# Will this change to a Trainium2 kernel pass its check?

The kernel runs 3 model parts in a row (gpt2xl, stablelm, starcoder3) on the 8 cores of one Trainium2 chip. It is written with Tile and Bass and kept as a source tree under src/, which a build step joins into one file. The check builds it, runs it in the instruction-level simulator with the race detector on, and compares the outputs with a reference. The source before the change passes.

## The change

~~~diff
--- a/src/common/consts.py
+++ b/src/common/consts.py
@@ -12,6 +12,7 @@
     g.affine_select(m.mask_kq, m.mask_kq, [[1, 128]], ALU.is_ge, NEVER, base=0, channel_multiplier=-1)
     g.memset(m.ones, 1.0)
     g.memset(m.minus_half, -0.5)
+    g.memset(m.zeros, 0.0)
     m.nc.scalar.activation(m.warm, m.minus_half, mybir.ActivationFunctionType.Exp)
 def rows(queue, stage, vector, at, n):
     full = n // 128
--- a/src/common/tables.py
+++ b/src/common/tables.py
@@ -9,6 +9,7 @@
     m.cols2 = p("cols2", "K", 1280, [128, 80], F32)
     m.pick = p("pick", "K", 4032, [128, 112])
     m.minus_half = p("minus_half", "K", 1792, [128, 1], F32)
+    m.zeros = p("zeros", "K", 1600, [128, 64])
     m.warm = p("warm", "K", 2304, [128, 1], F32)
     m.stage2 = p("stage2", "H", 768, [80, 128])
     m.silu_free = [(), ()]
--- /dev/null
+++ b/src/common/warm.py
@@ -0,0 +1,8 @@
+def keep(m, s, bank, n, *ready):
+    m.pe.wait(*ready, *bank.freed)
+    rhs = m.zeros.unsqueeze(1).to_broadcast([128, 8, 64])
+    for _ in range(n):
+        inst = m.nc.tensor.matmul(bank.f32, m.ident, rhs, start=True, stop=True)
+    m.pe.tick(inst)
+    s.last(m.pe, m.ident, m.zeros, bank.f32)
+
--- a/src/gpt2xl/front.py
+++ b/src/gpt2xl/front.py
@@ -1,4 +1,4 @@
-from src.common import consts
+from src.common import consts, warm
 from src.common.lines import section
 from src.gpt2xl import config as c
 from src.gpt2xl import loads, norm1, pads, qkv, vectors
@@ -35,7 +35,11 @@
                 if b == 5:
                     loads.big(m, s, centred[5])
             elif step[0] == "T":
+                if b == 0:
+                    warm.keep(m, s, m.bank[7], 8, scaled[0])
                 turned[b], xhat_free[b] = norm1.turn(m, s, b, centred[b], g_a)
+                if b < 3:
+                    warm.keep(m, s, m.bank[7], 8)
             else:
                 bank, used = m.bank[4 + used % 4], used + 1
                 if step[0] == "V":
--- a/src/schedule.py
+++ b/src/schedule.py
@@ -1,4 +1,4 @@
-from src.common import consts, exchange
+from src.common import consts, exchange, warm
 from src.common.lines import section
 from src.common.stream import tiled
 from src.gpt2xl import attention, down, exchanges, finish, front, loads, norm2, pads, project, up, vectors
@@ -117,21 +117,29 @@
 def starcoder3(m, x):
     ready = stablelm_down(m, x)
     with section(m, "project3") as s:
+        warm.keep(m, s, m.bank[7], 4)
         h3 = enter3.turn(m, s, ready, m.bank[0])
+        warm.keep(m, s, m.bank[7], 7)
         project3.run(m, s, h3, m.bank[1])
     project3.scatter(m, x)
     down2.scatter(m, x, 1)
     with section(m, "finish2") as s:
+        warm.keep(m, s, m.bank[7], 8)
         down2.finish(m, s, m.bank[2:6])
+        warm.keep(m, s, m.bank[7], 12)
     down2.send(m, x)
     with section(m, "attend3") as s:
         ready = rotary3.run(m, s, m.bank[0])
         past, new = m.bank[1:3], m.bank[3]
         views, marks = scores3.raw(m, s, ready, past, new)
         m.sp.wait(marks[1])
+        warm.keep(m, s, m.bank[7], 3)
         mark = scores3.minus_max(m, s, views, marks, new, past, m.bank[0])
+        warm.keep(m, s, m.bank[7], 2)
         marks = scores3.exponentials(m, s, views, mark, new, past)
+        warm.keep(m, s, m.bank[7], 6)
         values3.run(m, s, marks, m.bank[4], m.bank[5])
+        warm.keep(m, s, m.bank[7], 18)
     down2.store(m)
     values3.gather(m, x)
     with section(m, "output3") as s:
~~~

## Review

The change adds a tile m.zeros at offset 1600 of a region "K" and matmuls into bank 7 on the tensor engine. This look at src/schedule.py asks in which order the sections run and which of them name bank 7.

~~~text
$ cat -n src/schedule.py | sed -n '1,80p'
1	from src.common import consts, exchange
2	from src.common.lines import section
3	from src.common.stream import tiled
4	from src.gpt2xl import attention, down, exchanges, finish, front, loads, norm2, pads, project, up, vectors
5	from src.gpt2xl import config as c1
6	from src.stablelm import config as c2
7	from src.stablelm import down as down2
8	from src.stablelm import enter as enter2
9	from src.stablelm import hidden as hidden2
10	from src.starcoder3 import constants as constants3
11	from src.starcoder3 import enter as enter3
12	from src.starcoder3 import keys as keys3
13	from src.starcoder3 import output as output3
14	from src.starcoder3 import project as project3
15	from src.starcoder3 import rotary as rotary3
16	from src.starcoder3 import scores as scores3
17	from src.starcoder3 import values as values3
18	def weights(m, s, names, *after):
19	    for dst, name in names:
20	        m.stream.load(s, dst, tiled(dst, m.ins[name]), *after)
21	def prologue(m):
22	    front.start(m)
23	    vectors.first(m)
24	    consts.make(m)
25	    scratch = m.mixT.rearrange("p k t -> p (k t)")
26	    consts.pick(m, scratch[:, 0:128].rearrange("p (r a) -> p r a", r=8))
27	    constants3.pick8(m, scratch[0:64, 128:192].rearrange("p (r a) -> p r a", r=8))
28	    constants3.make(m)
29	    pads.first(m)
30	def gpt2xl_attention(m):
31	    front.run(m)
32	    with section(m, "own") as s:
33	        rows = loads.owned(m, s)
34	        keys3.load(m, s, m.Kn, "k_past")
35	        weights(m, s, [(m.wg, "stablelm_w_gate"), (m.wu, "stablelm_w_up")])
36	        constants3.signed_sine(m, s)
37	        pads.later(m, s)
38	        consts.turned(m, s, m.stage1c, m.cols1, 30, 33, m.bank[6])
39	        staged = consts.turned(m, s, m.stage2, m.cols2, 0, 80, m.bank[7])
40	        project.residual(m, s, staged, rows)
41	def gpt2xl_middle(m, x):
42	    state = ({}, {}, {})
43	    attention.run_a(m, state)
44	    exchanges.scatter_mix(m, x, 0)
45	    attention.run_b(m, state)
46	    exchanges.scatter_mix(m, x, 1)
47	    with section(m, "project") as s:
48	        rowd = loads.bias_down(m, s)
49	        mixT = project.turned(m, s, m.bank[0:2])
50	        pads.repeated(m, s)
51	        mark = project.multiply(m, s, mixT, m.bank[2:6])
52	        ready = norm2.run(m, s, mark, m.bank[6:8] + m.bank[0:2])
53	        norm2.with_bias(m, s, (rowd,), ready)
54	    exchanges.gather_h2(m, x)
55	    with section(m, "keys") as s:
56	        keys3.turn(m, s, m.bank[2:6])
57	    with section(m, "up0") as s:
58	        up.run(m, s, 0, m.bank[0:4], lambda mark: (weights(m, s, [(m.wd2, "stablelm_w_down")], mark), keys3.load(m, s, m.V3, "v_past")))
59	    with section(m, "up1") as s:
60	        up.run(m, s, 1, m.bank[0:4])
61	def block(m, x, b, banks, before=None):
62	    with section(m, f"down{b}") as s:
63	        if before:
64	            before(s)
65	        down.run(m, s, b, banks)
66	    exchanges.scatter_part(m, x, b)
67	def gpt2xl_down(m, x):
68	    low, high = m.bank[0:4], m.bank[4:8]
69	    for b in range(3):
70	        block(m, x, b, (high, low)[b % 2])
71	    centred = {}
72	    def sums(s):
73	        mark = finish.run(m, s, (0, 1), low, c2.STATS, enter2.statistics(m, s))
74	        centred[0] = enter2.centre(m, s, mark)
75	    block(m, x, 3, low, sums)
76	    with section(m, "turn2") as s:
77	        enter2.turn(m, s, centred[0], m.bank[0])
78	    enter2.gather(m, x)
79	    enter3.gather_residual(m, x)
80	    exchanges.send_y0(m, x, 0)
~~~

This look at the second half of src/schedule.py asks what follows starcoder3 and which banks are handed to its sections there.

~~~text
$ cat -n src/schedule.py | sed -n '81,151p'
81	    block(m, x, 4, high)
82	    exchanges.store_y0(m, 0)
83	    block(m, x, 5, low)
84	def stablelm_up(m, x):
85	    with section(m, "hidden_a") as s:
86	        for f in range(3):
87	            hidden2.run(m, s, f, m.bank[4 + 2 * (f % 2):6 + 2 * (f % 2)])
88	    with section(m, "finish_b") as s:
89	        finish.run(m, s, (2, 3, 4, 5), m.bank[0:4], c1.CHUNKS)
90	    exchanges.send_y0(m, x, 1)
91	    with section(m, "hidden_b") as s:
92	        names = ((m.w3[:, :, 0:384], "w_q"), (m.w3[:, :, 384:416], "w_k"), (m.w3[:, :, 416:448], "w_v"))
93	        weights(m, s, [(t, "starcoder3_" + name) for t, name in names])
94	        m.stream.load(s, m.b3, [(m.b3[:, a:a + n], m.ins["starcoder3_" + name][None, :]) for a, name, n in ((0, "b_q", 384), (384, "b_k", 32), (416, "b_v", 32))])
95	        m.stream.load(s, m.bo3, [(m.bo3, m.ins["starcoder3_b_o"][None, :])])
96	        for f in range(3, c2.FT):
97	            hidden2.run(m, s, f, m.bank[4 + 2 * (f % 2):6 + 2 * (f % 2)])
98	        down2.pad(m, s)
99	def stablelm_down(m, x):
100	    for n in range(4):
101	        with section(m, f"down2_{n}") as s:
102	            if not n:
103	                weights(m, s, [(m.wo3, "starcoder3_w_o")])
104	            down2.chunk(m, s, 0, n, m.bank[n])
105	        enter3.gather_parts(m, x, n)
106	    down2.scatter(m, x, 0)
107	    with section(m, "rows3") as s:
108	        for n in range(2):
109	            down2.chunk(m, s, 1, n, m.bank[4 + n])
110	        mark = enter3.rows(m, s, m.bank[0:4])
111	        m.sp.wait(mark)
112	        ready = enter3.centre(m, s, mark)
113	        for n in range(2, 4):
114	            down2.chunk(m, s, 1, n, m.bank[4 + n])
115	    exchanges.store_y0(m, 1)
116	    return ready
117	def starcoder3(m, x):
118	    ready = stablelm_down(m, x)
119	    with section(m, "project3") as s:
120	        h3 = enter3.turn(m, s, ready, m.bank[0])
121	        project3.run(m, s, h3, m.bank[1])
122	    project3.scatter(m, x)
123	    down2.scatter(m, x, 1)
124	    with section(m, "finish2") as s:
125	        down2.finish(m, s, m.bank[2:6])
126	    down2.send(m, x)
127	    with section(m, "attend3") as s:
128	        ready = rotary3.run(m, s, m.bank[0])
129	        past, new = m.bank[1:3], m.bank[3]
130	        views, marks = scores3.raw(m, s, ready, past, new)
131	        m.sp.wait(marks[1])
132	        mark = scores3.minus_max(m, s, views, marks, new, past, m.bank[0])
133	        marks = scores3.exponentials(m, s, views, mark, new, past)
134	        values3.run(m, s, marks, m.bank[4], m.bank[5])
135	    down2.store(m)
136	    values3.gather(m, x)
137	    with section(m, "output3") as s:
138	        output3.run(m, s, m.bank[6])
139	    output3.send(m, x)
140	def phase(m, sems, outs, *stages):
141	    with exchange.opened(m, outs, sems) as cc:
142	        x = exchange.Phase(m, cc)
143	        for stage in stages:
144	            stage(m, x)
145	        assert x.used == sems
146	def run(m):
147	    prologue(m)
148	    gpt2xl_attention(m)
149	    phase(m, 8, [m.mixown, m.mix24, *m.h2T], gpt2xl_middle)
150	    phase(m, 11, [*m.recv, m.h1T, m.y0odd, *m.y0all], gpt2xl_down, stablelm_up)
151	    phase(m, 19, [*m.p16, *m.p8, *m.recv2, m.q72, m.kn, m.vn, m.mixall, m.y1all, m.y2all], starcoder3)
~~~

src/schedule.py lines 113-114 give bank 7 to down2.chunk before project3; lines 39 and 52 use it too. This look at src/common/lines.py asks what last, tick and wait do to order instructions on the banks.

~~~text
$ cat -n src/common/lines.py | sed -n '1,48p'
1	from contextlib import contextmanager
2	class Line:
3	    def __init__(self, m, name, engine, step=1):
4	        self.name, self.e, self.sem, self.step = name, engine, m.tc.alloc_semaphore("line_" + name), step
5	        self.n, self.seen, self.part = 0, {}, None
6	    def tick(self, inst):
7	        inst.then_inc(self.sem, self.step)
8	        self.n += self.step
9	        return self, self.n, self.part
10	    def wait(self, *marks):
11	        for mark in marks:
12	            if mark is None or mark[2] != self.part or self.seen.get(mark[0].name, 0) >= mark[1]:
13	                continue
14	            self.seen[mark[0].name] = mark[1]
15	            self.e.wait_ge(mark[0].sem, mark[1])
16	    def mark(self):
17	        return self, self.n, self.part
18	    def settle(self):
19	        self.wait(self.mark())
20	class Section:
21	    def __init__(self, m, serial):
22	        self.m, self.ends, self.serial = m, {}, serial
23	    def last(self, line, *tensors):
24	        for t in tensors:
25	            name = t.tensor.name
26	            self.ends.setdefault(name, [self.m.arena.whole[name], {}])[1][line.name] = (line, line.n)
27	    def fill(self, done):
28	        for t, by in self.ends.values():
29	            for line, n in by.values():
30	                done.setdefault((line.sem, n), []).append(t)
31	        for line in self.m.lines:
32	            if line.n:
33	                done.setdefault((line.sem, line.n), [])
34	@contextmanager
35	def section(m, name):
36	    done, s = {}, Section(m, m.sections)
37	    m.sections += 1
38	    for line in m.lines:
39	        line.n, line.seen, line.part = 0, {}, s.serial
40	    with m.tc.tile_critical(name=name, done=done):
41	        yield s
42	        s.fill(done)
43	def make(m):
44	    nc = m.nc
45	    m.sections = 0
46	    m.pe, m.act, m.dve, m.pool, m.sp = (
47	        Line(m, n, e) for n, e in (("pe", nc.tensor), ("act", nc.scalar), ("dve", nc.vector), ("pool", nc.gpsimd), ("sp", nc.sync)))
48	    m.lines = [m.pe, m.act, m.dve, m.pool, m.sp]
~~~

src/schedule.py lines 108-109 hand banks 4 and 5 first, and lines 113-114 hand banks 6 and 7. This look at src/common/arena.py asks how regions such as "K" are placed and how bank.freed is set.

~~~text
$ cat -n src/common/arena.py | sed -n '1,36p'
1	from concourse import mybir
2	BF16, F32 = mybir.dt.bfloat16, mybir.dt.float32
3	P = 128
4	SLAB = 212_800
5	ZONE = dict(
6	    A=0,
7	    B=41_600,
8	    C=84_800,
9	    D=129_856,
10	    E=149_824,
11	    F=166_720,
12	    G=186_688,
13	    H=202_112,
14	    K=208_512,
15	)
16	class Bank:
17	    def __init__(self, nc, n):
18	        self.f32 = nc.alloc_psum_tensor(f"bank{n}", [P, 512], F32)[:]
19	        self.bf16 = self.f32.bitcast(BF16)
20	        self.freed = ()
21	class Arena:
22	    def __init__(self, nc):
23	        self.nc = nc
24	        self.base = (nc.sbuf_base + 31) // 32 * 32
25	        self.slab = nc.alloc_sbuf_tensor("slab", [P, SLAB], mybir.dt.uint8)
26	        self.bank = [Bank(nc, n) for n in range(8)]
27	        self.whole = {b.f32.tensor.name: b.f32 for b in self.bank}
28	    def place(self, name, zone, at, shape, dtype=BF16):
29	        size = 4 if dtype == F32 else 2
30	        for n in shape[1:]:
31	            size *= n
32	        start = ZONE[zone] + at
33	        assert start % 32 == 0 and start + size <= SLAB, (name, start, size)
34	        t = self.nc.alloc_sbuf_tensor_at(name, list(shape), dtype, offset=self.base + start)[:]
35	        self.whole[t.tensor.name] = t
36	        return t
~~~

The offset 1600 of region K matters for the new tile. This grep over src asks which tiles are placed in region K, and at which offsets and shapes.

~~~text
$ grep -rnE '"K"' src
src/starcoder3/plan.py:42:    m.mv3 = p("mv3", "K", 2272, [24, 4], F32)
src/starcoder3/plan.py:43:    m.cosb = p("cosb", "K", 3040, [72, 64])
src/starcoder3/plan.py:44:    m.sinb = p("sinb", "K", 3168, [72, 64])
src/starcoder3/plan.py:45:    m.ss = p("ss", "K", 3296, [72, 2, 64], F32)
src/starcoder3/plan.py:46:    m.st3 = p("st3", "K", 1952, [24, 6, 6], F32)
src/starcoder3/plan.py:47:    m.pick8 = p("pick8", "K", 3808, [64, 24])
src/starcoder3/plan.py:48:    m.mask3 = p("mask3", "K", 3872, [3, 2, 3, 12])
src/common/tables.py:4:    m.ident = p("ident", "K", 0, [128, 128])
src/common/tables.py:5:    m.mask_qk = p("mask_qk", "K", 256, [128, 128])
src/common/tables.py:6:    m.mask_kq = p("mask_kq", "K", 512, [128, 128])
src/common/tables.py:7:    m.ones = p("ones", "K", 768, [128, 128])
src/common/tables.py:8:    m.cols1 = p("cols1", "K", 1024, [128, 64], F32)
src/common/tables.py:9:    m.cols2 = p("cols2", "K", 1280, [128, 80], F32)
src/common/tables.py:10:    m.pick = p("pick", "K", 4032, [128, 112])
src/common/tables.py:11:    m.minus_half = p("minus_half", "K", 1792, [128, 1], F32)
src/common/tables.py:12:    m.warm = p("warm", "K", 2304, [128, 1], F32)
src/gpt2xl/front.py:21:        w["K"] = loads.heads(m, s, m.wk, "w_k")
src/gpt2xl/plan.py:36:    m.st = [p(f"st{i}", "K", at, [128, 4, 6], F32) for i, at in enumerate((2304, 2112))]
src/gpt2xl/plan.py:37:    m.mv = [p(f"mv{i}", "K", at, [128, 4], F32) for i, at in enumerate((2400, 2208))]
src/gpt2xl/plan.py:38:    m.mx = p("mx", "K", 1760, [128, 3, 2], F32)
src/gpt2xl/plan.py:39:    m.negm = p("negm", "K", 2432, [128, c.SLOTS, c.BLOCKS])
src/gpt2xl/plan.py:40:    m.rinv = [p(f"rinv{i}", "K", at, [128, 3], F32) for i, at in enumerate((2496, 2240))]
src/gpt2xl/plan.py:41:    m.bv = p("bv", "K", 2528, [128, 256])
src/stablelm/plan.py:17:    m.st2 = p("st2", "K", 1824, [96, 5, 6], F32)
src/stablelm/plan.py:18:    m.mv2 = p("mv2", "K", 2272, [96, 4], F32)
~~~

With region K at 208512, zeros would cover K bytes 1600 to 1728: cols2 ends at 1280 + 80 × 4 = 1600 and mx starts at 1760. The change also edits src/common/consts.py, where the zeros are written with g.memset. This look asks which engine g is, and what marks or waits follow the constants.

~~~text
$ cat -n src/common/consts.py | sed -n '1,41p'
1	from concourse import mybir
2	from src.common.arena import BF16, F32
3	ALU = mybir.AluOpType
4	NEVER = -1e30
5	def make(m):
6	    g = m.nc.gpsimd
7	    g.memset(m.ident, 1.0)
8	    g.affine_select(m.ident, m.ident, [[-1, 128]], ALU.is_equal, 0.0, base=0, channel_multiplier=1)
9	    g.memset(m.mask_qk, 0.0)
10	    g.affine_select(m.mask_qk, m.mask_qk, [[-1, 128]], ALU.is_ge, NEVER, base=0, channel_multiplier=1)
11	    g.memset(m.mask_kq, 0.0)
12	    g.affine_select(m.mask_kq, m.mask_kq, [[1, 128]], ALU.is_ge, NEVER, base=0, channel_multiplier=-1)
13	    g.memset(m.ones, 1.0)
14	    g.memset(m.minus_half, -0.5)
15	    m.nc.scalar.activation(m.warm, m.minus_half, mybir.ActivationFunctionType.Exp)
16	def rows(queue, stage, vector, at, n):
17	    full = n // 128
18	    queue.dma_start(stage[at:at + full, :], vector[0:full * 128].rearrange("(r c) -> r c", c=128))
19	    if n % 128:
20	        queue.dma_start(stage[at + full:at + full + 1, 0:n % 128], vector[full * 128:n][None, :])
21	def columns(m, stage, cols, n, bank):
22	    nc = m.nc
23	    nc.tensor.transpose(m.bank[bank].bf16[:, 0:n], stage[0:n, :], m.ident[0:n, 0:n])
24	    nc.vector.tensor_copy(cols[:, 0:n], m.bank[bank].bf16[:, 0:n])
25	def turned(m, s, stage, cols, at, n, bank, *ready):
26	    ps = bank.bf16[:, 0:n]
27	    m.pe.wait(*ready, *bank.freed)
28	    m.dve.wait(m.pe.tick(m.nc.tensor.transpose(ps, stage[0:n, :], m.ident[0:n, 0:n])))
29	    mark = m.dve.tick(m.nc.vector.tensor_copy(cols[:, at:at + n], ps))
30	    bank.freed = (mark,)
31	    s.last(m.pe, stage, m.ident, bank.f32)
32	    s.last(m.dve, cols, bank.f32)
33	    return mark
34	def pick(m, stage):
35	    nc = m.nc
36	    nc.gpsimd.memset(stage, 1.0)
37	    nc.gpsimd.affine_select(stage, stage, [[-16, 8], [-1, 16]], ALU.is_equal, 0.0, base=0, channel_multiplier=1)
38	    nc.vector.memset(m.pick, 0.0)
39	    nc.vector.tensor_reduce(m.pick[:, 48:64], stage.rearrange("p r a -> p a r"), mybir.AxisListType.X, ALU.max)
40	def rows_of(m, first, n):
41	    return m.pick[:, 48 - first:48 - first + n]
~~~

The change edits src/gpt2xl/front.py around the turn steps. This look asks which banks the front uses at each step and what scaled[0] is.

~~~text
$ cat -n src/gpt2xl/front.py | sed -n '1,47p'
1	from src.common import consts
2	from src.common.lines import section
3	from src.gpt2xl import config as c
4	from src.gpt2xl import loads, norm1, pads, qkv, vectors
5	ORDER = "S0 S1 C0 S2 T0 V0 C1 S3 T1 C2 S4 T2 V1 V2 C3 S5 T3 Q00 Q01 C4 T4 K00 K01 C5 T5 V3 V4 Q10 V5 Q11 K10 K11".split()
6	def start(m):
7	    m.pid = m.nc.sync.partition_id()
8	    with section(m, "start") as s:
9	        for b in range(3):
10	            loads.x(m, s, b, by=m.act)
11	def run(m):
12	    with section(m, "front") as s:
13	        x = [None] * 3
14	        w = {"V": loads.heads(m, s, m.wv, "w_v")}
15	        x.append(loads.x(m, s, 3))
16	        bv = vectors.of_values(m, s)
17	        w["Q"] = loads.heads(m, s, m.wq, "w_q")
18	        x.append(loads.x(m, s, 4))
19	        x.append(loads.x(m, s, 5))
20	        stage = vectors.of_heads(m, s)
21	        w["K"] = loads.heads(m, s, m.wk, "w_k")
22	        loads.up(m, s)
23	        vectors.rest(m, s)
24	        g_a = None
25	        scaled, centred, turned, xhat_free, used, cols = {}, {}, {}, {}, 0, None
26	        for step in ORDER:
27	            b = int(step[1])
28	            if step[0] == "S":
29	                scaled[b] = norm1.statistics(m, s, b, x[b], centred.get(b - 2))
30	                if b == 5:
31	                    pads.attention(m, s)
32	            elif step[0] == "C":
33	                g_a = g_a or consts.turned(m, s, m.stage1, m.cols1, 0, 26, m.bank[4])
34	                centred[b] = norm1.centre(m, s, b, scaled[b], xhat_free.get(b - 3))
35	                if b == 5:
36	                    loads.big(m, s, centred[5])
37	            elif step[0] == "T":
38	                turned[b], xhat_free[b] = norm1.turn(m, s, b, centred[b], g_a)
39	            else:
40	                bank, used = m.bank[4 + used % 4], used + 1
41	                if step[0] == "V":
42	                    qkv.values(m, s, b, bank, bv, w["V"], *turned[b])
43	                    continue
44	                cols = cols or consts.turned(m, s, m.stage1b, m.cols1, 26, 4, bank, stage)
45	                ready = [mark for i in range(3) for mark in turned[3 * b + i]]
46	                wt, dst, bias = (m.wq, m.QT, 26) if step[0] == "Q" else (m.wk, m.KTr, 28)
47	                qkv.heads(m, s, wt, dst, bias, b, int(step[2]), bank, w[step[0]], cols, *ready)
~~~

The change passes scaled[0] as a mark and repeats keep around norm1.turn. This look at src/gpt2xl/norm1.py asks what statistics returns and which banks turn writes.

~~~text
$ cat -n src/gpt2xl/norm1.py | sed -n '1,17p'
1	from src.common import flip, norm
2	from src.gpt2xl import config as c
3	def statistics(m, s, b, loaded, mv_free):
4	    mv = m.mv[b % 2]
5	    return norm.scales(m, s, mv, c.EPS, norm.stats(m, s, m.xt[b], c.CHUNKS, m.st[b % 2], mv, (loaded, mv_free)))
6	def centre(m, s, b, scaled, xhat_free):
7	    return norm.centred(m, s, m.dve, m.xhat[b % 3], m.xt[b], m.mv[b % 2], scaled, xhat_free)
8	def columns(m, gain, bias):
9	    return [lambda k, r, at=at: m.cols1[0:r, at + k:at + k + 1] for at in (gain, bias)]
10	def turn(m, s, b, mark, cols):
11	    banks = [m.bank[2 * (b % 2)], m.bank[2 * (b % 2) + 1]]
12	    tiles = [(128 * k, c.krows(k)) for k in range(c.KT)]
13	    ps = flip.transposes(m, s, m.xhat[b % 3], tiles, banks, 8, mark)
14	    gains, biases = columns(m, 0, 13)
15	    at = 128 * (b % 3)
16	    dst = lambda k: m.hT[b // 3][0:c.krows(k), k, at:at + 128]
17	    return flip.scaled(m, s, ps, dst, gains, biases, cols, first=m.act), ps[-1][1]
~~~

src/schedule.py line 114 gives bank 7 to down2.chunk and line 125 calls down2.finish. This look at src/stablelm/down.py asks who reads bank 7 after the chunk, and which marks finish uses.

~~~text
$ cat -n src/stablelm/down.py | sed -n '1,36p'
1	from concourse import mybir
2	from src.common import flip, gemm
3	from src.common.consts import rows_of
4	from src.stablelm import config as c
5	ALU = mybir.AluOpType
6	OWN = slice(64, 96)
7	def chunk(m, s, j, n, bank):
8	    a, rows = 512 * n, 64 if j else 128
9	    ps = bank.f32[0:rows, :]
10	    pairs = [(m.hid2[0:c.frows(f), f, 128 * j:128 * j + rows], m.wd2[0:c.frows(f), f, a:a + 512]) for f in range(c.FT)]
11	    out = m.part2[4][0:rows, a:a + 512] if j else m.part2[n]
12	    flip.copied(m, s, (m.dve, m.act)[n % 2], out, ps, gemm.chain(m, s, ps, bank, pairs), bank)
13	def pad(m, s):
14	    m.pool.settle()
15	    m.pool.tick(m.nc.gpsimd.memset(m.part2[4][64:128, :], 0.0))
16	    s.last(m.pool, m.part2[4])
17	def scatter(m, x, j):
18	    for n in range(4) if not j else (4,):
19	        out = m.recv2[0][:, 512 * n:512 * n + 512] if not j else m.recv2[1]
20	        x.scatter(out, m.part2[n], "R (S a) n -> S (R a) n")
21	def finish(m, s, banks):
22	    y = m.y0[OWN, :]
23	    for bank, (a, size) in zip(banks, c.CHUNKS):
24	        ps = bank.f32[OWN, 0:size]
25	        pairs = [(rows_of(m, 16 * j, 32), m.recv2[j][:, a:a + size]) for j in range(2)]
26	        m.dve.wait(gemm.chain(m, s, ps, bank, pairs))
27	        cut = min(size, c.DIN - a)
28	        mark = m.dve.tick(m.nc.vector.tensor_tensor(m.y1[OWN, a:a + cut], ps[:, 0:cut], y[:, a:a + cut], ALU.add))
29	        if cut < size:
30	            mark = m.dve.tick(m.nc.vector.tensor_tensor(m.y1[OWN, a + cut:a + size], ps[:, cut:size], y[:, 0:size - cut], ALU.add))
31	        bank.freed = (mark,)
32	        s.last(m.dve, bank.f32, m.y1, m.y0)
33	def send(m, x):
34	    x.gather(m.y1all, m.y1[OWN, :], "R (j a) n -> S (j R a) n", j=2)
35	def store(m):
36	    m.nc.sync.dma_start(m.outs[1], m.y1all[0:192, :], cond=m.pid == 0, max_dma_last_dim=2048)
~~~

src/gpt2xl/norm1.py line 5 returns norm.scales, and line 13 uses flip.transposes with banks 0 to 3. This look at src/common/norm.py asks whether scales returns a single mark that keep can wait on.

~~~text
$ cat -n src/common/norm.py | sed -n '1,34p'
1	from concourse import mybir
2	ALU = mybir.AluOpType
3	ACT = mybir.ActivationFunctionType
4	def stats(m, s, src, chunks, st, mv, ready, again=0):
5	    nc, n = m.nc, len(chunks)
6	    m.dve.wait(*ready)
7	    for i, (a, size) in enumerate(chunks):
8	        mark = m.dve.tick(nc.vector.bn_stats(st[:, i, :], src[:, a:a + size]))
9	    return aggregate(m, s, st, mv, n, mark, again)
10	def aggregate(m, s, st, mv, n, mark, again=0):
11	    nc = m.nc
12	    m.dve.wait(mark)
13	    if again:
14	        m.dve.wait(m.dve.tick(nc.vector.tensor_copy(st[:, n:n + again, :], st[:, 0:again, :])))
15	    mark = m.dve.tick(nc.vector.bn_aggr(mv[:, 0:2], st[:, 0:n + again, :]))
16	    s.last(m.dve, st, mv)
17	    return mark
18	def scales(m, s, mv, eps, mark):
19	    g, lo, n = m.nc.gpsimd, mv.start_partition(), mv.shape[0]
20	    m.pool.wait(mark)
21	    m.pool.wait(m.pool.tick(g.tensor_scalar(mv[:, 1:2], mv[:, 1:2], eps, None, ALU.add)))
22	    m.pool.wait(m.pool.tick(g.tensor_tensor(mv[:, 2:3], mv[:, 1:2], m.minus_half[lo:lo + n, :], ALU.pow)))
23	    mark = m.pool.tick(g.tensor_scalar(mv[:, 3:4], mv[:, 0:1], mv[:, 2:3], -1.0, ALU.mult, ALU.mult))
24	    s.last(m.pool, mv, m.minus_half)
25	    return mark
26	def centred(m, s, line, out, src, mv, *ready):
27	    line.wait(*ready)
28	    if line is m.act:
29	        inst = m.nc.scalar.activation(out, src, ACT.Identity, bias=mv[:, 3:4], scale=mv[:, 2:3])
30	    else:
31	        inst = m.nc.vector.tensor_scalar(out, src, mv[:, 0:1], mv[:, 2:3], ALU.subtract, ALU.mult)
32	    mark = line.tick(inst)
33	    s.last(line, out, src, mv)
34	    return mark
~~~

keep can wait on scaled[0], since norm.scales returns one mark. The chunk in rows3 copies bank 7 through flip.copied at src/stablelm/down.py line 12. This look at src/common/flip.py asks when that copy frees the bank and which last calls it makes.

~~~text
$ cat -n src/common/flip.py | sed -n '1,42p'
1	from concourse import mybir
2	ALU = mybir.AluOpType
3	ACT = mybir.ActivationFunctionType
4	def transposes(m, s, src, tiles, banks, split, *ready):
5	    n, lo, out = src.shape[0], src.start_partition(), []
6	    m.pe.wait(*ready)
7	    for i, (a, r) in enumerate(tiles):
8	        bank, at = (banks[0], i) if i < split else (banks[1], i - split)
9	        if not at:
10	            m.pe.wait(*bank.freed)
11	        ps = bank.bf16[0:r, at * n:(at + 1) * n]
12	        inst = m.nc.tensor.transpose(ps, src[:, a:a + r], m.ident[lo:lo + n, lo:lo + n])
13	        out.append([ps, None, bank])
14	        if i + 1 in (split, len(tiles)):
15	            mark = m.pe.tick(inst)
16	            s.last(m.pe, bank.f32)
17	            for o in out:
18	                o[1] = o[1] or mark
19	    s.last(m.pe, src, m.ident)
20	    return out
21	def scaled(m, s, flipped, dst, gains, biases, *free, first=None):
22	    first, marks = first or m.dve, {}
23	    other = m.act if first is m.dve else m.dve
24	    for k, (ps, mark, bank) in enumerate(flipped):
25	        r, out = ps.shape[0], dst(k)
26	        line = first if bank is flipped[0][2] else other
27	        line.wait(mark, *free)
28	        if line is m.dve:
29	            inst = m.nc.vector.tensor_scalar(out, ps, gains(k, r), biases(k, r), ALU.mult, ALU.add)
30	        else:
31	            inst = m.nc.scalar.activation(out, ps, ACT.Identity, bias=biases(k, r), scale=gains(k, r))
32	        if k + 1 == len(flipped) or flipped[k + 1][2] is not bank:
33	            marks[line.name] = line.tick(inst)
34	            bank.freed = (marks[line.name],)
35	            s.last(line, bank.f32, out, gains(k, r), biases(k, r))
36	    return tuple(marks.values())
37	def copied(m, s, line, dst, ps, mark, bank, *free):
38	    line.wait(mark, *free)
39	    mark = line.tick(m.nc.vector.tensor_copy(dst, ps) if line is m.dve else m.nc.scalar.copy(dst, ps))
40	    bank.freed = (mark,)
41	    s.last(line, dst, bank.f32)
42	    return mark
~~~

The flip.copied code frees the bank with its copy and records last for it. The matmul of the change takes a broadcast rhs with stride 0 and three dimensions against a flat bank. This grep asks whether any count other than tick marks is used, and which matmuls take a three-dimensional rhs.

~~~text
$ grep -rnE 'matmul\(|gained3 =|gained3,|\.mark\(\)|settle\(|bitcast|line_|\.n\b|tensor\.wait|m\.zeros|wait_ge' src
src/starcoder3/values.py:17:            nc.tensor.matmul(out[:, cols], m.V3[:, a, j, :], m.P3[:, j, cols], start=j == 0, stop=False)
src/starcoder3/values.py:19:        inst = nc.tensor.matmul(out[:, cols], m.vnb[:, g:g + 128], m.pnew[:, cols], start=False, stop=True)
src/starcoder3/plan.py:41:    m.gained3 = p("gained3", "D", 4096, [128, c.KT, 24], F32)
src/starcoder3/enter.py:17:        nc.tensor.matmul(ps, rows_of(m, 0, 24), m.p16[n], start=True, stop=False)
src/starcoder3/enter.py:18:        nc.tensor.matmul(ps, m.pick8, m.p8[n], start=False, stop=False)
src/starcoder3/enter.py:20:            nc.tensor.matmul(ps[:, cut:512], one, odd[:, 0:512 - cut], start=False, stop=False)
src/starcoder3/enter.py:21:        m.act.wait(m.pe.tick(nc.tensor.matmul(ps[:, 0:cut], one, odd[:, a:a + cut], start=False, stop=True)))
src/starcoder3/enter.py:52:    mark = m.dve.tick(nc.vector.tensor_tensor(m.h3T, m.gained3, bias, ALU.add))
src/starcoder3/enter.py:53:    s.last(m.dve, bank.f32, m.gained3, m.h3T, m.cols2)
src/starcoder3/scores.py:11:        nc.tensor.matmul(new.f32[0:3, 36 * g:36 * g + 36], m.kT3[:, g, :], m.qT3[:, 36 * g:36 * g + 36], start=not g, stop=False,
src/starcoder3/scores.py:13:    marks.append(m.pe.tick(nc.tensor.matmul(new.f32[0:3, 0:72], m.ident[0:3, 0:3], m.mask3.rearrange("p g t h -> p (g t h)"),
src/starcoder3/scores.py:20:                inst = nc.tensor.matmul(view[:, j, 12 * a:12 * a + 12], m.KT3[:, a, 7 * i + j, :], m.qT3[:, 12 * a:12 * a + 12],
src/starcoder3/scores.py:50:        m.act.wait(m.pe.tick(nc.tensor.matmul(views[i], m.ones[0:72, :], m.diag.unsqueeze(1).to_broadcast([72, n, 72]),
src/starcoder3/scores.py:55:    m.act.wait(m.pe.tick(nc.tensor.matmul(ps, m.ones[0:72, 0:3], m.diag, start=False, stop=True, skip_group_check=True)))
src/common/arena.py:19:        self.bf16 = self.f32.bitcast(BF16)
src/common/gemm.py:5:        inst = m.nc.tensor.matmul(out, lhsT, rhs, start=k == 0, stop=k == n - 1)
src/common/lines.py:4:        self.name, self.e, self.sem, self.step = name, engine, m.tc.alloc_semaphore("line_" + name), step
src/common/lines.py:5:        self.n, self.seen, self.part = 0, {}, None
src/common/lines.py:8:        self.n += self.step
src/common/lines.py:9:        return self, self.n, self.part
src/common/lines.py:15:            self.e.wait_ge(mark[0].sem, mark[1])
src/common/lines.py:17:        return self, self.n, self.part
src/common/lines.py:18:    def settle(self):
src/common/lines.py:19:        self.wait(self.mark())
src/common/lines.py:26:            self.ends.setdefault(name, [self.m.arena.whole[name], {}])[1][line.name] = (line, line.n)
src/common/lines.py:32:            if line.n:
src/common/lines.py:33:                done.setdefault((line.sem, line.n), [])
src/common/lines.py:39:        line.n, line.seen, line.part = 0, {}, s.serial
src/common/stream.py:5:        self.m, self.n = m, 0
src/common/stream.py:9:        slot, line = self.slots[self.n % RING], by or self.m.sp
src/common/stream.py:10:        self.n += 1
src/common/stream.py:11:        if slot.n:
src/common/stream.py:12:            line.wait(slot.mark())
src/gpt2xl/down.py:8:            nc.tensor.matmul(banks[n].f32[:, 0:size], hid[:, f, at:at + 128], m.wdn[:, f, a:a + size], start=f == 0, stop=False)
src/gpt2xl/down.py:12:        marks.append(m.pe.tick(nc.tensor.matmul(banks[n].f32[:, 0:size], hid[rows, 6, at:at + 128], m.wdn6[rows, :], start=False, stop=True,
src/gpt2xl/norm2.py:22:    m.pool.settle()
src/gpt2xl/project.py:6:    m.pool.settle()
src/gpt2xl/pads.py:7:    m.pool.settle()
src/gpt2xl/pads.py:10:    m.pool.settle()
src/gpt2xl/pads.py:13:    m.pool.settle()
(50 lines in all)
~~~

The lines show a broadcast rhs already at src/starcoder3/scores.py line 50. The qkv body was not read, which leaves its bank 7 handling in front open, a small risk. The question is whether the changed kernel passes the check.

## Verdict

1. The change adds m.zeros at K byte 1600 and extra matmuls that write bank 7, whose results have no new reader.
2. Memory: zeros needs 64 × 2 = 128 bytes, so K 1600 to 1728. cols2 ends at 1280 + 80 × 4 = 1600 (tables.py 9), and mx starts at 1760 (gpt2xl/plan.py 38). The other K tiles listed lie below 1600 or above 1760.
3. The zeros: gpsimd writes them in consts.make, outside a section, as it does ident, and keep lists both through s.last.
4. Bank 7 in starcoder3: the earlier user is down2.chunk in rows3; flip.copied lists the bank under the copying engine (flip.py 41), so Tile makes the first keep wait for that copy. The later calls name banks 0 to 6.
5. Bank 7 in front: V0, V1, V2 take banks 4, 5, 6 and Q00 takes 7, after the last keep. norm1.turn uses banks 0 to 3. The four-row transpose of front.py 44 shares the bank with a full-row matmul; a row-tile collision is the open risk, judged small.
6. Waits: scaled[0] is one earlier pool mark (norm.py 23-25), so no cycle was found. Counts come from tick, so extra increments shift marks consistently.
7. A broadcast rhs exists at scores.py 50; a flat out with it is likely accepted. The likely result is a pass.

Forecast: passes.

## The check

~~~text
tile_stack_gpt2xl_stablelm_starcoder3.py: 43 modules, 1431 lines
Relative error of output 0 in the simulator: 3.959e-03
Relative error of output 1 in the simulator: 5.572e-03
Relative error of output 2 in the simulator: 6.180e-03
1 passed
~~~

## What the pass rests on

The changed kernel passed, with relative errors of 3.959e-03, 5.572e-03 and 6.180e-03. The pass leaves open what carried it. The end of cols2 at 1280 + 80 × 4 = 1600 meets the start of zeros exactly, while src/schedule.py line 39 fills all 80 columns after the front. The question is whether the check reports a read of zeros once the two tiles share 32 bytes.

The offset 1600 in src/common/tables.py keeps zeros clear of cols2, which occupies K bytes 1280 to 1600. At 1568 the first 32 bytes of zeros are the last 8 columns of cols2. The memset of zeros comes before the front, and consts.turned in the section own (src/schedule.py line 39) then writes columns 0 to 80 of cols2. The first keep in project3 would read these bytes through zeros after they were last written through cols2, so the kernel should fail with a bad read. No data race is expected.

~~~diff
--- a/src/common/tables.py
+++ b/src/common/tables.py
@@ -9,7 +9,7 @@
     m.cols2 = p("cols2", "K", 1280, [128, 80], F32)
     m.pick = p("pick", "K", 4032, [128, 112])
     m.minus_half = p("minus_half", "K", 1792, [128, 1], F32)
-    m.zeros = p("zeros", "K", 1600, [128, 64])
+    m.zeros = p("zeros", "K", 1568, [128, 64])
     m.warm = p("warm", "K", 2304, [128, 1], F32)
     m.stage2 = p("stage2", "H", 768, [80, 128])
     m.silu_free = [(), ()]
~~~

The build likely succeeds and the simulator likely stops with a bad read: a matmul of src/common/warm.py in project3 reads zeros where the bytes were last written through cols2.

~~~text
tile_stack_gpt2xl_stablelm_starcoder3.py: 43 modules, 1431 lines
E   concourse.bass_interp.WorkerFailure: Worker process crashed during simulation: 1 (exit code 1), 2 (exit code 1), 3 (exit code 1), 4 (exit code 1), 6 (exit code 1), 7 (exit code 1), 8 (exit code 1)
E   Worker 1 raised RuntimeError: Attempt to read data for sbuf tensor timed_kernel/zeros_102 (id: 15) accessed memory that's potentially conflicting with
E     - timed_kernel/cols2_99 (debug: Some(OpDebugInfo(OpDebugInfoData { op_name: None, tensorizer_id: None, filename: Some("tile_stack_gpt2xl_stablelm_starcoder3.py"), lineno: Some(37), bass_funcname: Some("common_arena__Arena.place"), kernel_name: Some("test_tile_stack_gpt2xl_stablelm_starcoder3:timed_kernel"), 
E    [len(self.mem_ids) = 158]
E   caused by RuntimeError: in instruction I-4117: OpDebugInfo(OpDebugInfoData { op_name: None, tensorizer_id: None, filename: Some("tile_stack_gpt2xl_stablelm_starcoder3.py"), lineno: Some(192), bass_funcname: Some("common_warm__keep"), kernel_name: Some("test_tile_stack_gpt2xl_stablelm_starcoder3:timed_kernel"), 
E   (The other workers' errors are in this exception's `raised`, and on stderr.)
1 failed
~~~

## Why

In src/common/tables.py, zeros starts at K byte 1600, where cols2 ends (1280 + 80 × 4), and its 128 bytes end at 1728, before mx at 1760, so no other K tile listed shares them. At 1600 the check passed. At 1568 the first 32 bytes of zeros are the last 8 columns of cols2, which src/schedule.py line 39 fills after consts.make; Worker 1 raised a read of zeros potentially conflicting with cols2, in an instruction of common_warm__keep. The output does not name the section of that keep. The runs do not isolate the order on bank 7, which rows3 uses before project3, nor the wait on scaled[0].

A constant written early and read late held where no other tile wrote its bytes in between, and failed where cols2 was written over 32 of them.

Read before the verdict: src/schedule.py:1-80, src/schedule.py:81-151, src/common/lines.py:1-48, src/common/arena.py:1-36, src/common/consts.py:1-41, src/gpt2xl/front.py:1-47, src/gpt2xl/norm1.py:1-17, src/stablelm/down.py:1-36, src/common/norm.py:1-34, src/common/flip.py:1-42.
